# Will this change to a Trainium2 kernel pass its check?

The kernel runs 3 model parts in a row (bertb, ebf, cerebras) on the 8 cores of one Trainium2 chip. It is written with Tile and Bass and kept as a source tree under src/, which a build step joins into one file. The check builds it, runs it in the instruction-level simulator with the race detector on, and compares the outputs with a reference. The source before the change passes.

## The change

~~~diff
--- a/src/bertb/attend.py
+++ b/src/bertb/attend.py
@@ -31,15 +31,15 @@
     nc.vector.wait_ge(att["mx"], 3 * g + 3)
     if g >= 8:
         nc.vector.wait_ge(att["rw"], g - 7)
-    softmax.neg_max(nc, k.t["nm"][0:m, g % 8 : g % 8 + 1], k.t["pm"][0:m, 3 * g % 12 : 3 * g % 12 + 3], att["nm"])
+    softmax.neg_max(nc, k.t["nm"][0:m, g % 8, 64:65], k.t["pm"][0:m, 3 * g % 12 : 3 * g % 12 + 3], att["nm"])
 def turn(k, c, u):
     nc, att = k.nc, k.s.att
     m, g = units(c)[u][1], unit0(c) + u
     nc.tensor.wait_ge(att["nm"], g + 1)
     if u == 0 and c >= 2:
         nc.tensor.wait_ge(att["mv"], c - 1)
-    row = k.arena.bank(mix_bank(c), 1, m, 128 * u, row0=64)
-    nc.tensor.matmul(row, k.t["nm"][0:m, g % 8 : g % 8 + 1], k.t["ident"][0:m, 0:m], start=True, stop=True).then_inc(att["rw"], 1)
+    rows = k.arena.bank(mix_bank(c), 128, m, 128 * u)
+    nc.tensor.matmul(rows, k.t["nm"][0:m, g % 8], k.t["ident"][0:m, 0:m], start=True, stop=True).then_inc(att["rw"], 1)
 def row_copy(k, c):
     head, q0, nq = CHUNKS[c]
     k.nc.scalar.wait_ge(k.s.att["rw"], unit0(c + 1))
--- a/src/bertb/attend_order.py
+++ b/src/bertb/attend_order.py
@@ -29,6 +29,7 @@
     nc.vector.wait_ge(s.pe, n.pe)
     for edge in (slice(0, 4), slice(T - SEG0 + 4, T - SEG0 + 12)):
         nc.vector.memset(k.t["mixa"][:, edge], 0.0)
+    y.wait(nc.vector, project.columns(k, y))
     for j, piece in enumerate(PIECES[:EARLY]):
         run(k, (attend.score, *piece))
         if j % 2:
--- a/src/bertb/ffn.py
+++ b/src/bertb/ffn.py
@@ -111,10 +111,12 @@
             op = accumulate(k.nc, halves(k, i, DOWN[i])[b], [(t["hidT"][:, h, COLS[i]], part)], start=False, stop=h == 23)
         if h == 23 or (i == 0 and h % 6 == 5):
             y.up("pe", op)
-    def run(self, late_pads):
+    def run(self, late_pads, following):
         k, y, self.late_pads = self.k, self.y, late_pads
         for step, i, h in FLOW[3:]:
-            if step in ("project", "turn"):
+            if step == "next":
+                following()
+            elif step in ("project", "turn"):
                 getattr(self, step)(i)
             else:
                 getattr(self, step)(i, h)
--- a/src/bertb/plan.py
+++ b/src/bertb/plan.py
@@ -20,7 +20,6 @@
         ("own", [120, 2, D], BF16, 67136),
         ("gm_bm", [120, 2, D], BF16, 70208),
         ("pm", [128, 12], F32, 73280),
-        ("nm", [128, 16], BF16, 73344),
         ("bkq", [128, 3], F32, 73376),
         ("y0a", [128, 384], BF16, 73568),
         ("y0b", [120, D], BF16, 75104),
@@ -30,6 +29,7 @@
         ("mixa", [64, PAD - SEG0 + 4], BF16, 4096),
         ("send", [128, 8, LOC], BF16, 6688),
         ("rinv", [64, 512], F32, 9632),
+        ("nm", [128, 8, 128], BF16, 11712),
     ]
     ffn = [
         ("zhat1", [120, D], BF16, 13824),
@@ -43,6 +43,7 @@
     return hid | A.table(arena, A.WORK, A.END, first + over_xs + ffn)
 PROJECT_AT = 20
 TURN_AT, UP_AT = 16, 20
+NEXT_AT = 18
 BESIDE = 12
 def flow():
     out = [("vec", 1, 0), ("project", 1, 0), ("turn", 1, 0)]
@@ -54,12 +55,12 @@
         if x >= UP_AT:
             out += up0[(x - UP_AT) * BESIDE // (48 - UP_AT) : (x - UP_AT + 1) * BESIDE // (48 - UP_AT)]
     for h in range(24):
-        out += up0[BESIDE + h : BESIDE + h + 1] + [("down", 0, h)]
+        out += [("next", 0, 0)] * (h == NEXT_AT) + up0[BESIDE + h : BESIDE + h + 1] + [("down", 0, h)]
     return out
 def raises(step, tile, h):
     if step == "down":
         return int(h % 24 == 23 if tile else h % 6 == 5)
-    return {"vec": 3, "project": 1 + tile, "turn": 2, "up": 1}[step]
+    return {"vec": 3, "project": 1 + tile, "turn": 2, "next": 2, "up": 1}[step]
 PE_PROJECT, PE_ATTEND, PE_VEC = 1, 18, 21
 FLOW, AFTER = flow(), {}
 PE_END = PE_VEC
--- a/src/bertb/project.py
+++ b/src/bertb/project.py
@@ -29,11 +29,13 @@
         tile(k, y, tiles, i)
     heads = {"row": select(k, y, k.t["rows0"][0:1, B_KQV : B_KQV + 576].rearrange("p (i c) -> p i c", i=3), ("row", 48))}
     heads["k"] = select(k, y, k.t["wkqv"][:, 0], ("wk", 32))
+    warm(k, 6, 4)
     columns = biases(k, y, heads["row"])
     heads["q"] = select(k, y, k.t["wkqv"][:, 1], ("wq", 32))
     for engine in (k.nc.scalar, k.nc.vector):
         y.wait(engine, columns)
     chunk(k, y, tiles, 0, 0, heads["k"])
+    warm(k, 6, 3)
     chunk(k, y, tiles, 0, 1, heads["q"])
     for i in range(4, 10):
         tile(k, y, tiles, i)
@@ -126,6 +128,9 @@
     nc.gpsimd.tensor_tensor(halves[0], halves[0], halves[1], ALU.add).then_inc(s.pool, 1)
     nc.gpsimd.memset(k.t["send"][64:128], 0.0).then_inc(s.pool, 1)
     return n._replace(pool=n.pool + 7)
+def columns(k, y):
+    k.nc.vector.wait_ge(k.s.pe, PE_ATTEND)
+    return y.up("dve", k.nc.vector.memset(k.t["nm"][:], 0.0))
 def windows(tensor, first, width):
     rows, cols = tensor.shape
     return bass.AP(tensor, first, [[cols, rows], [32, 24], [1, width]])
--- a/src/ebf/attend.py
+++ b/src/ebf/attend.py
@@ -61,24 +61,26 @@
     def taps(self, g):
         self.done["taps", g] = conv.taps(self.k, self.y, g, 7, self.done["bank7"])
     def project(self, g):
-        self.done["project"] = conv.project(self.k, self.y, g, 7, self.done["bank7"])
+        self.done["project", g] = conv.project(self.k, self.y, g, 7, self.done["bank7"])
     def local(self, g):
-        if g in (0, 1, 2):
+        if g < 3:
             self.done["bank7"] = conv.gate(self.k, self.y, g, 7, self.done["taps", g])
-        elif g == 3:
-            self.done["bank7"] = conv.local(self.k, self.y, 0, 7, self.done["project"])
-    def begin(self, queries, bank4):
-        self.bank4 = bank4
+        elif g < 5:
+            self.done["bank7"] = conv.local(self.k, self.y, g - 3, 7, self.done["project", g - 3])
+    def begin(self, queries, bank4, gained):
+        self.bank4, self.done["bank7"] = bank4, gained
         self.y.wait(self.k.nc.tensor, queries)
         self.score(0)
+        self.taps(0)
         tables.load(self.k, tables.LOG_EXP)
         self.bias(0)
         self.bias(1)
         self.exponential(0)
     def run(self, gained):
         k, y, t = self.k, self.y, self.k.t
-        self.done["bank7"] = gained
-        steps = iter(ATTEND[1:])
+        self.local(0)
+        y.wait(k.nc.tensor, gained)
+        steps = iter(ATTEND[2:])
         for p in range(HEADS // 2 + 1):
             if 0 < p < HEADS // 2:
                 self.bias(2 * p)
@@ -91,7 +93,8 @@
             elif p:
                 self.copy(2 * p - 2)
                 self.copy(2 * p - 1)
-            self.local(p - 1)
+            if p:
+                self.local(p)
             if p < HEADS // 2:
                 self.exponential(2 * p + 1)
             for step, i in steps:
--- a/src/ebf/gate.py
+++ b/src/ebf/gate.py
@@ -72,10 +72,10 @@
         else:
             y.up("act", nc.scalar.activation(out=out, in_=src, func=ACT.Identity, bias=bias[c], scale=gain[c]))
     return y.at("dve"), y.at("pool"), y.at("act")
-def edges(k, y, gained):
-    t = k.t
+def edges(k, y, gained, chunks):
+    u, par = k.t["uT"][:, chunks], k.t["par"]
     y.wait(k.nc.vector, *gained)
     for side, edge in ((2, slice(0, 4)), (3, slice(LOC - 4, LOC))):
-        y.up("dve", k.nc.vector.tensor_scalar(t["uT"][:, :, edge], t["uT"][:, :, edge], t["par"][:, side : side + 1], None, ALU.mult))
+        y.up("dve", k.nc.vector.tensor_scalar(u[:, :, edge], u[:, :, edge], par[:, side : side + 1], None, ALU.mult))
     return y.at("dve")
 
--- a/src/ebf/hand.py
+++ b/src/ebf/hand.py
@@ -8,7 +8,6 @@
     nc.gpsimd.wait_ge(s.tx, 64)
     nc.gpsimd.wait_ge(s.dve, n.dve)
     nc.gpsimd.wait_ge(s.act, n.act)
-    exchange.gather(k, k.dram["y1_all"][:, :], x, "seg2", "R p f -> S (R p) f")
     norm.stats(nc, s, n.dve, halves(x), t["stat"], m, 0, EPS, t["par"], [(s.dve, n.dve), (s.act, n.act)])
     norm.apply(nc, s, n.dve + 4, n.pool + 1, t["xhat3"][:], x, t["stat"], m, 0)
     return n._replace(dve=n.dve + 5, pool=n.pool + 1)
@@ -26,5 +25,6 @@
     nc.gpsimd.wait_ge(s.dve, n.dve + 1)
     to, mine = t["hand_all"][:].rearrange("p r c q -> p r (c q)"), t["hand_own"][:].rearrange("p c q -> p (c q)")
     exchange.gather(k, to, mine, "hand", "R p f -> S p R f")
+    exchange.gather(k, k.dram["y1_all"][:, :], t["y1"][0:m, :], "seg2", "R p f -> S (R p) f")
     return n._replace(dve=n.dve + 1, pe=n.pe + 1)
 
--- a/src/ebf/merge.py
+++ b/src/ebf/merge.py
@@ -2,7 +2,7 @@
 from src.common.mm import accumulate, cols, pair
 from src.common.types import ACT, ALU
 from src.common.vec import column
-from src.ebf import conv, taps
+from src.ebf import taps
 from src.ebf.config import LOC, MID, OWN, near
 from src.ebf.plan import B_MERGE
 def project(k, y):
@@ -21,7 +21,6 @@
     taps.merge(k, y, 8, 12)
     y.wait(nc.scalar, turned[1])
     copied.append(y.up("act", nc.scalar.copy(flat(1), k.arena.bank16(1, 128, 3 * LOC))))
-    conv.local(k, y, 1, 5, conv.project(k, y, 1, 5, copied[0]))
     stream.arrived(nc.tensor, k.s, w)
     y.wait(nc.tensor, *copied)
     done = []
--- a/src/ebf/plan.py
+++ b/src/ebf/plan.py
@@ -5,20 +5,19 @@
 from src.common.types import BF16, F32
 from src.ebf.config import D, LOC, MID, OWN
 def attend_flow():
-    out = [("score", 0)]
+    out, local = [("score", 0), ("taps", 0)], [("taps", 1), ("taps", 2), ("project", 0), ("project", 1)]
     for p in range(6):
         out += [("product", 2 * p - 2)] * (p > 0) + [("turn", 2 * p)] + [("score", p + 1)] * (p < 5)
-        out += [(("taps", p), ("project", 0))[p == 3]] * (p < 4) + [("product", 2 * p - 1)] * (p > 0) + [("turn", 2 * p + 1)]
+        out += local[p : p + 1] + [("product", 2 * p - 1)] * (p > 0) + [("turn", 2 * p + 1)]
     return out + [("product", 10), ("product", 11)]
-PE_NORM = before.PE_END
-PE_KEYS = PE_NORM + 2
+PE_KEYS = before.PE_END
 PE_GATE = PE_KEYS + 8
 PE_QUERIES = PE_GATE + 27
 PE_ATTEND = PE_QUERIES + 6
 ATTEND = attend_flow()
 AFTER = {step: PE_ATTEND + i + 1 for i, step in enumerate(ATTEND)}
 PE_PROJECT = PE_ATTEND + len(ATTEND)
-PE_MERGE = PE_PROJECT + 9
+PE_MERGE = PE_PROJECT + 8
 PE_NORM_M = PE_MERGE + 5
 PE_UP = PE_NORM_M + 3
 PE_DOWN = PE_UP + 12
@@ -88,7 +87,7 @@
         bias(1),
     ]
     for b in range(2):
-        out.append(Unit(f"ebf_out{b}", [128, 6, D], by_chunks(rows("out", D * b, D * b + D), 3), PE_PROJECT + 3))
+        out.append(Unit(f"ebf_out{b}", [128, 6, D], by_chunks(rows("out", D * b, D * b + D), 3), AFTER["project", 1]))
     out.append(Unit("ebf_o", [128, 6, D], by_chunks(w("o", 0, D), 3), PE_MERGE))
     for b in range(2):
         out.append(Unit(f"ebf_merge{b}", [128, 6, D], by_chunks(rows("merge", D * b, D * b + D), 3), PE_NORM_M))
--- a/src/schedule.py
+++ b/src/schedule.py
@@ -37,8 +37,7 @@
             pid = consts.index(k)
             k.u.update(stream.place(arena, bertb_plan.units(ins) + ebf_plan.units(ins, dram["pbpad"], pid) + cer_plan.units(ins, pid)))
             first += [u.tensor[:] for u in k.u.values()]
-            n = bertb(k, pid)
-            n = ebf(k, n, pid)
+            n = ebf(k, *bertb(k, pid), pid)
         store(nc, tc, pid, [(outs[0][:, :], dram["y0"][:, :])])
         last = [x[:] for name, x in late.items() if name != "y2_all0"] + [t[name][:] for name in cer_plan.FROM_BEFORE]
         last += [u.tensor[:] for u in k.u.values() if u.name.startswith("cerebras")] + [arena.psum[:], dram["y1_all"][:]]
@@ -81,9 +80,12 @@
     stream.load(nc, s, units[2:upto])
     nc.sync.wait_ge(s.keys, exchange.ARRIVED)
     stream.load(nc, s, units[upto:])
-    flow.run(x1_pads)
-    n = norms.norm_m1(k, y.n, [bertb_plan.AFTER["down", 1, x] for x in (23, 47)])
-    return taps.select(k, n)
+    marks = []
+    def following():
+        y.n = taps.select(k, norms.norm_m1(k, y.n, [bertb_plan.AFTER["down", 1, x] for x in (23, 47)]))
+        marks.extend(norm_in.emit(k, y))
+    flow.run(x1_pads, following)
+    return y, marks
 def early_loads(k, pid):
     early = [u for u in k.u.values() if not u.after]
     step = lambda lo, hi: stream.load(k.nc, k.s, early[lo:hi])
@@ -98,10 +100,8 @@
     cer_load.columns(k, pid)
     load.own_last(k, pid)
     step(8, 11)
-def ebf(k, n, pid):
-    y = Tally(k, n)
-    h_a, h_g = norm_in.emit(k, y)
-    keys, values = ebf_project.keys_values(k, y, h_a)
+def ebf(k, y, normed, pid):
+    keys, values = ebf_project.keys_values(k, y, normed[0])
     ready = y.n.dve
     ebf_project.send(k, y, keys, values)
     n = y.n
@@ -117,9 +117,9 @@
     queries = y.at("act")
     gained = gate.gains(k, y, scaled)
     attention = ebf_attend.Attention(k, y, rows)
-    attention.begin(queries, scaled)
+    attention.begin(queries, scaled, gate.edges(k, y, gained[:1], slice(0, 7)))
     taps.late_pads(k, y, gained)
-    attention.run(gate.edges(k, y, gained))
+    attention.run(gate.edges(k, y, gained, slice(7, 12)))
     exchange.grant(k, "hand_free", dve=y.n.dve)
     output.send(k, y.n)
     y.n = cer_load.zero(k, y.n)
~~~

## Review

The diff moves the layer-end normalisation and the start of the second block into the FLOW list at step NEXT_AT, through a callback passed to run in src/bertb/ffn.py. This look opens that file to ask which banks the up and down steps of tile 0 use.

~~~text
$ cat -n src/bertb/ffn.py | sed -n '1,80p'
1	from src.bertb import norms
2	from src.bertb.config import LOC, WIDE
3	from src.bertb.plan import AFTER, ATT, B_DOWN, B_O, FLOW, PE_END
4	from src.common import hidden, stream, vec
5	from src.common.mm import accumulate, cols, pair
6	from src.common.types import ACT
7	from src.common.vec import column
8	from src.ebf import taps
9	COLS = (slice(0, 64), slice(64, WIDE))
10	TOKENS = (slice(0, 64), slice(64, LOC))
11	PROJECT, UP, DOWN = (1, 0), ((3, 5, 0, 2), (3, 4, 5, 0)), (4, 6)
12	EARLY = 6
13	def halves(k, i, bank):
14	    if i:
15	        return [pair(k.arena, bank, 128)[:, b] for b in range(2)]
16	    return [k.arena.bank(bank, 64, 384, row0=64 * b) for b in range(2)]
17	def pads(k, y):
18	    y.wait(k.nc.gpsimd, y.at("pool"))
19	    for name in ("recv", "hidT"):
20	        y.up("pool", k.nc.gpsimd.memset(k.t[name][:, :, LOC:], 0.0))
21	def late_pads(k, y):
22	    y.wait(k.nc.gpsimd, (k.s.pe, AFTER["turn", 1, 0]))
23	    return [y.up("pool", k.nc.gpsimd.memset(ap, 0.0)) for ap in (k.t["x1T"][:, :, LOC:], k.t["rows1"][:])]
24	class Flow:
25	    def __init__(self, k, y, pads):
26	        self.k, self.y, self.pads, self.free, self.there, self.bias = k, y, pads, {}, {}, cols(k.t["vec"], column("bertb_b_up"), 24)
27	    def beside(self):
28	        k, y = self.k, self.y
29	        out = {35: [self.vec], 37: [lambda: self.residual(1)], 42: [lambda: self.project(1)]}
30	        for c in range(EARLY):
31	            out.setdefault(36 + c, []).append(lambda c=c: taps.gate(k, y, c, c + 1))
32	        return out
33	    def vec(self):
34	        k, y = self.k, self.y
35	        k.nc.tensor.wait_ge(k.s.att["mx"], ATT["mx"])
36	        y.n = vec.transpose(k.nc, k.s, y.n, k.arena, k.t["vec_rows"], k.t["ident"], k.t["vec"], 2)
37	        self.free[2] = y.at("dve")
38	        taps.query_bias(k, y)
39	    def residual(self, i):
40	        k, t = self.k, self.k.t
41	        k.nc.tensor.wait_ge(k.s.first["own"], 64)
42	        k.nc.tensor.wait_ge(k.s.first["rows0"], 32)
43	        rows, m = ((64, 64), (120, 128))[i]
44	        for b, ps in enumerate(halves(k, i, PROJECT[i])):
45	            accumulate(k.nc, ps, [(t["ident"][0:rows, 0:m], t["own"][0:rows, i, 384 * b : 384 * b + 384])], stop=False)
46	        for b, ps in enumerate(halves(k, i, PROJECT[i])):
47	            accumulate(k.nc, ps, [(t["ones"][:, 0:m], t["rows0"][:, B_O + 384 * b : B_O + 384 * b + 384])], start=False, stop=False)
48	    def project(self, i):
49	        k, y, t = self.k, self.y, self.k.t
50	        wo = [k.u[f"bertb_wo{h}"] for h in range(2)]
51	        if i:
52	            for w in wo:
53	                stream.arrived(k.nc.tensor, k.s, w)
54	            y.wait(k.nc.tensor, self.pads)
55	        else:
56	            self.residual(0)
57	        for sem in (("mix0b", "mix0c"), ("mix0a",))[i]:
58	            k.nc.tensor.wait_ge(k.s.rx[sem], 16)
59	        marks, ps = [], halves(k, i, PROJECT[i])
60	        for r, b in [(r, b) for b in range(2) for r in range(8)] if i else [(r, b) for r in range(8) for b in range(2)]:
61	            w = wo[r % 2].tensor[:, r // 2, 384 * b : 384 * b + 384]
62	            op = accumulate(k.nc, ps[b], [(t["recv"][:, r, COLS[i]], w)], start=False, stop=r == 7)
63	            if r == 7 and (i or b):
64	                marks.append(y.up("pe", op))
65	        self.there["normed", i] = norms.norm_a1(k, y, marks) if i else norms.norm_a0(k, y)
66	    def turn(self, i):
67	        k, y = self.k, self.y
68	        self.there["x1T", i] = (norms.turn0, norms.turn1)[i](k, y, self.there["normed", i])
69	        self.free[2] = self.there["x1T", i][0]
70	        if i:
71	            self.free |= dict.fromkeys((3, 4, 5), (k.s.att["ex"], ATT["ex"]))
72	            self.free[0] = self.there["normed", 1][1]
73	    def up(self, i, h):
74	        k, y, t = self.k, self.y, self.k.t
75	        w = k.u[f"bertb_up{h // 6}"]
76	        if h == 0:
77	            y.wait(k.nc.tensor, *self.there["x1T", i])
78	        if i and h % 6 == 0:
79	            stream.arrived(k.nc.tensor, k.s, w)
80	        bank = UP[i][h % 4]
~~~

The lines printed show the tables DOWN = (4, 6) and UP = ((3, 5, 0, 2), (3, 4, 5, 0)), so the tile 0 down step holds bank 4 and the up steps of tile 0 use banks 3, 5, 0 and 2. Lines 80 onward are to show how the up results are released and how run ends.

~~~text
$ cat -n src/bertb/ffn.py | sed -n '80,130p'
80	        bank = UP[i][h % 4]
81	        ps = k.arena.bank(bank, 128, (64, 120)[i])
82	        weights = lambda c: w.tensor[:, c, 128 * (h % 6) : 128 * (h % 6) + 128]
83	        pairs = [(weights(c), t["x1T"][:, c, TOKENS[i]]) for c in range(6)]
84	        hidden.chunk(k, ps, pairs, self.free[bank], y.n.pe + 1, t["hidT"][:, h, TOKENS[i]], ACT.Gelu_apprx_tanh, self.bias[h])
85	        y.add(pe=1, act=1)
86	        self.free[bank] = self.there["hid", i, h] = y.at("act")
87	    def down_bias(self, i):
88	        k, t = self.k, self.k.t
89	        m = (64, 128)[i]
90	        if i:
91	            k.nc.tensor.wait_ge(k.s.att["mv"], ATT["mv"])
92	            self.y.wait(k.nc.tensor, self.late_pads)
93	        else:
94	            self.y.wait(k.nc.tensor, self.free[DOWN[0]])
95	        for b, ps in enumerate(halves(k, i, DOWN[i])):
96	            accumulate(k.nc, ps, [(t["ones"][:, 0:m], t["rows0"][:, B_DOWN + 384 * b : B_DOWN + 384 * b + 384])], stop=False)
97	        for c in range(3):
98	            for b, ps in enumerate(halves(k, i, DOWN[i])):
99	                accumulate(k.nc, ps[:, 128 * c : 128 * c + 128], [(t["x1T"][:, 3 * b + c, COLS[i]], t["ident"][:])], start=False, stop=False)
100	    def down(self, i, h):
101	        k, y, t = self.k, self.y, self.k.t
102	        if h == 0:
103	            self.down_bias(i)
104	        each, h = ([h // 24] if i else [0, 1]), h % 24
105	        w = k.u[f"bertb_down{h // 6}"]
106	        if each == [0] and h % 6 == 0:
107	            stream.arrived(k.nc.tensor, k.s, w)
108	        y.wait(k.nc.tensor, self.there["hid", i, h])
109	        for b in each:
110	            part = w.tensor[:, h % 6, 384 * b : 384 * b + 384]
111	            op = accumulate(k.nc, halves(k, i, DOWN[i])[b], [(t["hidT"][:, h, COLS[i]], part)], start=False, stop=h == 23)
112	        if h == 23 or (i == 0 and h % 6 == 5):
113	            y.up("pe", op)
114	    def run(self, late_pads):
115	        k, y, self.late_pads = self.k, self.y, late_pads
116	        for step, i, h in FLOW[3:]:
117	            if step in ("project", "turn"):
118	                getattr(self, step)(i)
119	            else:
120	                getattr(self, step)(i, h)
121	            if (step, i, h) == ("up", 1, 12):
122	                taps.gate(k, y, EARLY, 12)
123	        assert y.n.pe == PE_END
~~~

Independently of the release order, the diff calls norm_in.emit from the callback in src/schedule.py. Its file is opened to ask which banks it writes, which tiles it reads and which waits it puts on each engine.

~~~text
$ cat -n src/ebf/norm_in.py | sed -n '1,60p'
1	from src.common import norm, transpose
2	from src.common.mm import cols, halves
3	from src.common.vec import column
4	from src.ebf.config import EPS, LOC
5	def emit(k, y):
6	    nc, s, t = k.nc, k.s, k.t
7	    x = t["y0b"][:]
8	    y.wait(nc.vector, y.at("dve"))
9	    norm.stats(nc, s, y.n.dve, halves(x), t["stat"], LOC, 16, EPS, t["par"])
10	    norm.apply(nc, s, y.n.dve + 4, y.n.pool + 1, t["xhat"][:], x, t["stat"], LOC, 16)
11	    y.add(dve=5, pool=1)
12	    y.wait(nc.tensor, y.at("dve"))
13	    transpose.to_psum(nc, s, k.arena, t["xhat"], t["ident"], LOC, (0, 1))
14	    y.add(pe=2)
15	    nc.vector.wait_ge(s.pe, y.n.pe - 1)
16	    nc.scalar.wait_ge(s.pe, y.n.pe)
17	    marks = []
18	    for out, g, b in (("haT", "ebf_g_a", "ebf_b_a"), ("hgT", "ebf_g_g", "ebf_b_g")):
19	        outs = [t[out][:, c, :] for c in range(6)]
20	        gain, bias = cols(t["vec"], column(g), 6), cols(t["vec"], column(b), 6)
21	        transpose.out_dve(nc, s, k.arena, outs, gain, bias, LOC, 0)
22	        transpose.out_act(nc, s, k.arena, outs, gain, bias, LOC, 1)
23	        y.add(dve=3, act=3)
24	        marks.append((y.at("dve"), y.at("act")))
25	    return marks
~~~

Emit line 13 hands banks 0 and 1 to to_psum, and the PE wait just before it, at line 12, is for the vector count, while up steps of tile 0 use bank 0 at h % 4 == 2. The hidden.chunk release of that bank matters: this look prints src/common/hidden.py whole, to ask which engine reads the up result and under what wait.

~~~text
$ grep -rnE . src/common/hidden.py
1:from src.common.mm import accumulate
2:def chunk(k, ps, pairs, free, pe, out, func, bias):
3:    nc, s = k.nc, k.s
4:    accumulate(nc, ps, pairs, after=free).then_inc(s.pe, 1)
5:    nc.scalar.wait_ge(s.pe, pe)
6:    nc.scalar.activation(out=out, in_=ps, func=func, bias=bias).then_inc(s.act, 1)
~~~

The callback first calls norms.norm_m1 and taps.select, as the diff of src/schedule.py shows. Printing src/bertb/norms.py is to answer which engines run in its functions and which waits stand there.

~~~text
$ grep -rnE . src/bertb/norms.py
1:from src.bertb.config import EPS
2:from src.common import norm
3:from src.common.mm import cols, halves, pair
4:from src.common.types import ACT, ALU
5:from src.common.vec import column
6:def stats0(k, n, ps, shift):
7:    nc, s, stat = k.nc, k.s, k.t["stat"]
8:    nc.vector.bn_stats(out=stat[:, 0:6], in_=ps).then_inc(s.dve, 1)
9:    nc.vector.wait_ge(s.dve, n.dve + 1)
10:    nc.vector.tensor_copy(stat[0:64, 6:12], stat[64:128, 0:6]).then_inc(s.dve, 1)
11:    nc.vector.wait_ge(s.dve, n.dve + 2)
12:    two = stat[0:64, 0:12].rearrange("p (a b) -> p a b", a=2)
13:    nc.vector.bn_aggr(out=stat[0:64, norm.MEAN : norm.VAR + 1], in_=two).then_inc(s.dve, 1)
14:    norm.rstd(nc, s, n.dve + 3, stat, 64, 0, EPS, k.t["par"])
15:    if shift:
16:        norm.shift_op(nc, s, n.pool + 1, stat, 64, 0)
17:    nc.vector.wait_ge(s.pool, n.pool + 1 + shift)
18:    last = norm.SHIFT if shift else norm.RSTD
19:    nc.vector.tensor_copy(stat[64:128, norm.MEAN : last + 1], stat[0:64, norm.MEAN : last + 1]).then_inc(s.dve, 1)
20:def norm_a1(k, y, there):
21:    x1, t, out = pair(k.arena, 0, 120), k.t, halves(k.t["zhat1"][:])
22:    norm.stats(k.nc, k.s, y.n.dve, x1, t["stat"], 120, 16, EPS, k.t["par"], there)
23:    y.add(dve=4, pool=1)
24:    marks = []
25:    for b in range(2):
26:        norm.apply(k.nc, k.s, y.n.dve, y.n.pool, out[:, b], x1[:, b], t["stat"], 120, 16)
27:        y.add(dve=1)
28:        marks.append(y.at("dve"))
29:    return marks
30:def turn1(k, y, normed):
31:    nc, t = k.nc, k.t
32:    gain, bias = cols(t["vec"], column("bertb_g_a"), 6), cols(t["vec"], column("bertb_b_a"), 6)
33:    src = lambda c: k.arena.bank16(2 if c < 4 else 1, 128, 120, 120 * (c % 4))
34:    for c in range(6):
35:        if c % 3 == 0:
36:            y.wait(nc.tensor, normed[c // 3])
37:        op = nc.tensor.transpose(src(c), t["zhat1"][:, 128 * c : 128 * c + 128], t["ident"][0:120, 0:120])
38:        if c in (3, 5):
39:            y.wait(nc.vector if c == 3 else nc.scalar, y.up("pe", op))
40:    for c in range(6):
(100 lines in all)
~~~

The callback also contains taps.select from src/ebf/taps.py, between norm_m1 and norm_in. Printing that file's non-empty lines is to answer which banks and engines select uses and what it counts in the tally.

~~~text
$ grep -rnE . src/ebf/taps.py
1:from src.common.types import ALU
2:from src.common.vec import column
3:from src.ebf.config import LOC, OWN, own
4:from src.ebf.plan import PE_GATE
5:def query_bias(k, y):
6:    b_q = k.t["vec"][:, column("ebf_b_q") : column("ebf_b_q") + 6]
7:    y.wait(k.nc.vector, y.at("dve"))
8:    y.up("dve", k.nc.vector.tensor_scalar(b_q, b_q, 0.125, None, ALU.mult))
9:def gate(k, y, lo, hi):
10:    diagonals(k, y, "dg7", column("ebf_taps"), 7, range(lo, hi))
11:def merge(k, y, lo, hi):
12:    if lo == 0:
13:        mid = k.t["vec"][:, column("ebf_merge_taps") + 12 : column("ebf_merge_taps") + 24]
14:        y.wait(k.nc.vector, y.up("dve", k.nc.vector.tensor_scalar(mid, mid, 1.0, None, ALU.add)))
15:    diagonals(k, y, "dg3", column("ebf_merge_taps"), 3, range(lo, hi))
16:def select(k, n):
17:    k.nc.gpsimd.memset(k.t["ones_f"][:], 1.0).then_inc(k.s.pool, 1)
18:    for name, first in (("sel", OWN), ("ha_own", OWN), ("qT", LOC)):
19:        k.nc.gpsimd.memset(k.t[name][..., first:], 0.0).then_inc(k.s.pool, 1)
20:    k.nc.gpsimd.wait_ge(k.s.pool, n.pool + 4)
21:    k.nc.gpsimd.tensor_copy(k.t["sel"][:, 0:OWN].rearrange("p (g q) -> p g q", g=3), own(k.t["ident"][0:LOC, 0:LOC])).then_inc(k.s.pool, 1)
22:    return n._replace(pool=n.pool + 5)
23:def prob_rows(k, n):
24:    k.nc.gpsimd.wait_ge(k.s.pool, n.pool)
25:    k.nc.gpsimd.wait_ge(k.s.pe, PE_GATE + 12)
26:    k.nc.gpsimd.memset(k.t["prob"][96:128], 0.0).then_inc(k.s.pool, 1)
27:    k.nc.gpsimd.wait_ge(k.s.pool, n.pool + 1)
28:    return n._replace(pool=n.pool + 1)
29:def late_pads(k, y, gained):
30:    y.wait(k.nc.gpsimd, *gained)
31:    for name in ("mT", "hid1T"):
32:        y.up("pool", k.nc.gpsimd.memset(k.t[name][:, :, OWN:], 0.0))
33:def diagonals(k, y, out, first, taps, chunks):
34:    t, shape = k.t, [128, taps, 128]
35:    for c in chunks:
36:        tap = t["vec"][:, first + c : first + c + 12 * (taps - 1) + 1 : 12]
37:        eye = t["ident"][:].unsqueeze(1).broadcast_to(shape)
38:        y.up("dve", k.nc.vector.tensor_tensor(t[out][:, c], eye, tap.unsqueeze(2).broadcast_to(shape), ALU.mult))
~~~

src/common/hidden.py has the scalar engine read each up result, with the bank released by its activation; src/ebf/taps.py lines 16-22 are memsets and a copy on gpsimd. The norm_m1 lines stayed beyond the cut, so lines 40-100 are to show whether its waits order the Gelu read of bank 0 before the transposes.

~~~text
$ cat -n src/bertb/norms.py | sed -n '40,100p'
40	    for c in range(6):
41	        out = t["x1T"][:, c, 64:184]
42	        if c < 4:
43	            y.up("dve", nc.vector.tensor_scalar(out, src(c), gain[c], bias[c], ALU.mult, ALU.add))
44	        else:
45	            y.up("act", nc.scalar.activation(out=out, in_=src(c), func=ACT.Identity, bias=bias[c], scale=gain[c]))
46	    return y.at("dve"), y.at("act")
47	def norm_a0(k, y):
48	    x0 = k.arena.bank(1, 128, 384)
49	    y.wait(k.nc.vector, y.at("pe"))
50	    stats0(k, y.n, x0, True)
51	    y.add(dve=5, pool=2)
52	    y.wait(k.nc.scalar, y.at("dve"))
53	    norm.normalize(k.nc, k.s, k.t["zhat0"][:], x0, k.t["stat"], 128, 0)
54	    y.add(act=1)
55	    return y.at("act")
56	def turn0(k, y, normed):
57	    nc, t = k.nc, k.t
58	    gain, bias = cols(t["vec"], column("bertb_g_a"), 6), cols(t["vec"], column("bertb_b_a"), 6)
59	    src = lambda c, lo, n: k.arena.bank16((2, 2, 1)[c], 128, n, 128 * (c % 2) + lo)
60	    y.wait(nc.tensor, normed)
61	    for c in range(3):
62	        op = nc.tensor.transpose(src(c, 0, 128), t["zhat0"][:, 128 * c : 128 * c + 128], t["ident"][:])
63	        if c:
64	            y.wait(nc.vector if c == 1 else nc.scalar, y.up("pe", op))
65	    for c in range(3):
66	        for half in range(2):
67	            chunk = c + 3 * half
68	            out, ps = t["x1T"][:, chunk, 0:64], src(c, 64 * half, 64)
69	            if c < 2:
70	                y.up("dve", nc.vector.tensor_scalar(out, ps, gain[chunk], bias[chunk], ALU.mult, ALU.add))
71	            else:
72	                y.up("act", nc.scalar.activation(out=out, in_=ps, func=ACT.Identity, bias=bias[chunk], scale=gain[chunk]))
73	    return y.at("dve"), y.at("act")
74	def norm_m1(k, n, pe):
75	    nc, s, t = k.nc, k.s, k.t
76	    ps = pair(k.arena, 6, 120)
77	    nc.vector.wait_ge(s.first["bcast"], 32)
78	    norm.stats(nc, s, n.dve, ps, t["stat"], 120, 16, EPS, k.t["par"], [(s.pe, x) for x in pe])
79	    nc.vector.wait_ge(s.dve, n.dve + 4)
80	    scale(k, n._replace(dve=n.dve + 4, pool=n.pool + 1), halves(t["tmp1"][:]), ps, halves(t["gm_bm"][:, 0, :]), t["stat"][0:120, 16:32])
81	    nc.vector.scalar_tensor_tensor(
82	        t["y0b"][:], t["tmp1"][:], t["stat"][0:120, 16 + norm.RSTD : 17 + norm.RSTD], t["gm_bm"][:, 1, :], ALU.mult, ALU.add
83	    ).then_inc(s.dve, 1)
84	    return n._replace(dve=n.dve + 6, pool=n.pool + 1)
85	def norm_m0(k, n, pe):
86	    nc, s, t = k.nc, k.s, k.t
87	    ps = k.arena.bank(4, 128, 384)
88	    nc.vector.wait_ge(s.first["bcast0"], 64)
89	    nc.vector.wait_ge(s.pe, pe)
90	    stats0(k, n, ps, False)
91	    nc.vector.wait_ge(s.dve, n.dve + 5)
92	    scale(k, n._replace(dve=n.dve + 5, pool=n.pool + 1), t["tmp0"][:], ps, t["gm_bm0"][:, 0, :], t["stat"][:, 0:16])
93	    rstd = t["stat"][:, norm.RSTD : norm.RSTD + 1]
94	    nc.vector.scalar_tensor_tensor(t["y0a"][:], t["tmp0"][:], rstd, t["gm_bm0"][:, 1, :], ALU.mult, ALU.add).then_inc(s.dve, 1)
95	    return n._replace(dve=n.dve + 7, pool=n.pool + 1)
96	def scale(k, n, tmp, ps, gain, stat):
97	    nc, s = k.nc, k.s
98	    nc.vector.scalar_tensor_tensor(tmp, ps, stat[:, norm.MEAN : norm.MEAN + 1], gain, ALU.subtract, ALU.mult).then_inc(s.dve, 1)
99	    nc.vector.wait_ge(s.dve, n.dve + 1)
100	    nc.vector.wait_ge(s.pool, n.pool)
~~~

norm_in writes xhat, haT and hgT, as its lines 10 and 18 show, now ahead of down steps 18 to 23 of tile 0. The diff's plan for the second block in src/ebf/plan.py is opened to ask at what offsets these tiles lie.

~~~text
$ cat -n src/ebf/plan.py | sed -n '22,99p'
22	PE_NORM_M = PE_MERGE + 5
23	PE_UP = PE_NORM_M + 3
24	PE_DOWN = PE_UP + 12
25	PE_HAND = PE_DOWN + 2
26	PE_END = PE_HAND + 2
27	B_V, B_MERGE, B_DOWN = 0, 768, 1536
28	PB = 1552
29	def tensors(arena):
30	    diagonals = A.table(arena, A.DIAG, A.WORK, [("dg7", [128, 12, 7, 128], BF16, 0), ("dg3", [128, 12, 3, 128], BF16, 21504)])
31	    return diagonals | A.table(
32	        arena, A.WORK, A.END,
33	        [
34	            ("rows1", [128, 2304], BF16, 0),
35	            ("mixn", [128, D], BF16, 4608),
36	            ("mixT1", [128, 6, LOC], BF16, 6144),
37	            ("aT", [128, 12, LOC], BF16, 9632),
38	            ("uT", [128, 12, LOC], BF16, 12512),
39	            ("cT", [128, 12, LOC], BF16, 15392),
40	            ("sq", [128, 12, LOC], BF16, 18272),
41	            ("mean_g", [128, LOC], F32, 21152),
42	            ("var_g", [LOC, 2], F32, 21632),
43	            ("diag_g", [LOC, LOC], F32, 27840),
44	            ("gated", [128, 12, MID], BF16, 22112),
45	            ("pairT", [128, 12, MID], BF16, 24576),
46	            ("mT", [128, 12, 128], BF16, 15392),
47	            ("ones_f", [128, 128], F32, 74592),
48	            ("prob", [128, 2, D], BF16, 29344),
49	            ("probT", [128, 2, 6, 128], BF16, 32416),
50	            ("key_all", [128, 8, 6, OWN], BF16, 35648),
51	            ("value_all", [128, 6, D], BF16, 44864),
52	            ("xhat", [LOC, D], BF16, 54080),
53	            ("haT", [128, 6, LOC], BF16, 55616),
54	            ("hgT", [128, 6, LOC], BF16, 57056),
55	            ("key_own", [128, 6, OWN], BF16, 58496),
56	            ("value_own", [OWN, D], BF16, 59648),
57	            ("qT", [128, 6, 128], BF16, 61184),
58	            ("x2", [OWN, D], BF16, 65792),
59	            ("xhat2", [OWN, D], BF16, 67328),
60	            ("h2T", [128, 6, OWN], BF16, 68864),
61	            ("hid1T", [128, 12, 128], BF16, 18464),
62	            ("y1", [OWN, D], BF16, 61184),
63	            ("hand_all", [128, 8, 6, 32], BF16, 62720),
64	            ("max_sum", [LOC, 24], F32, 28320),
65	            ("biased", [LOC, 2, D], F32, 62720),
66	            ("sel", [LOC, 128], BF16, 74336),
67	            ("ha_own", [128, 6, 128], BF16, 68672),
68	            ("xhat3", [32, D], BF16, 54080),
69	            ("hand_own", [128, 6, 32], BF16, 58496),
70	        ],
71	    )
72	def units(ins, pbpad, pid):
73	    w = lambda name, c0, c1: ins[f"ebf_w_{name}"][:, c0:c1].rearrange("(k p) n -> p k n", p=128)
74	    rows = lambda name, r0, r1: ins[f"ebf_w_{name}"][r0:r1, :].rearrange("(k p) n -> p k n", p=128)
75	    def bias(b):
76	        window = lambda q, r, n: bass.AP(pbpad, pid * -32 + (224 + 256 * q + r + 6 * b * PB), [[1, n], [PB, 6], [1, D]])
77	        parts = [(slice(40 * q + r, 40 * q + r + n), window(q, r, n)) for q in range(3) for r, n in ((0, 32), (32, 8))]
78	        return Unit(f"ebf_bias{b}", [LOC, 6, D], parts, AFTER[(("score", 3), ("turn", 11))[b]])
79	    part = lambda b, done, *own: Unit(f"ebf_in{b}", [128, 6, D], by_chunks(w("in", D * b, D * b + D), 3), PE_GATE + done, *own)
80	    values, attended = before.PE_VEC, before.AFTER["turn", 1, 0]
81	    out = [
82	        Unit("ebf_k", [128, 6, D], by_chunks(w("k", 0, D), 3), PE_KEYS + 7),
83	        part(2, 6, (A.WORK + 15392, values)),
84	        part(3, 12, (A.WORK + 24608, values)),
85	        Unit("ebf_v", [128, 6, D], by_chunks(w("v", 0, D), 3), PE_GATE, (A.WORK + 4608, attended)),
86	        bias(0), part(0, 19), part(1, 26),
87	        Unit("ebf_q", [128, 6, D], by_chunks(w("q", 0, D), 3), PE_ATTEND),
88	        bias(1),
89	    ]
90	    for b in range(2):
91	        out.append(Unit(f"ebf_out{b}", [128, 6, D], by_chunks(rows("out", D * b, D * b + D), 3), PE_PROJECT + 3))
92	    out.append(Unit("ebf_o", [128, 6, D], by_chunks(w("o", 0, D), 3), PE_MERGE))
93	    for b in range(2):
94	        out.append(Unit(f"ebf_merge{b}", [128, 6, D], by_chunks(rows("merge", D * b, D * b + D), 3), PE_NORM_M))
95	    for b in range(2):
96	        out.append(Unit(f"ebf_up{b}", [128, 6, D], by_chunks(w("mup", D * b, D * b + D), 3), PE_UP + 6 * b + 6))
97	    for b in range(2):
98	        out.append(Unit(f"ebf_down{b}", [128, 6, D], by_chunks(rows("mdown", D * b, D * b + D), 3), PE_HAND))
99	    return out
~~~

For overlaps the first block's table in src/bertb/plan.py is needed too, since the diff moves nm there to offset 11712 with 2048 bytes. This look asks which tiles surround nm and where hidT lies.

~~~text
$ cat -n src/bertb/plan.py | sed -n '1,80p'
1	from concourse import bass
2	from src.bertb.config import D, HALF, LOC, SEG0, T, WIDE
3	from src.common import arena as A
4	from src.common.stream import Unit, by_chunks
5	from src.common.types import BF16, F32
6	PAD = T + 8
7	def tensors(arena):
8	    first = [
9	        ("xs", [128, 10, D], BF16, 0),
10	        ("xT", [128, 6, PAD], BF16, 15360),
11	        ("wkqv", [128, 3, 6, 192], BF16, 30816),
12	        ("ka", [128, T], BF16, 42336),
13	        ("kb", [128, T], BF16, 44896),
14	        ("qa", [128, T], BF16, 47456),
15	        ("qbn", [64, PAD], BF16, 50016),
16	        ("qb", [128, 8 * HALF], BF16, 52608),
17	        ("vab", [128, 10, 2, 128], BF16, 54080),
18	        ("recv", [128, 8, WIDE], BF16, 59200),
19	        ("rows0", [128, 2112], BF16, 62272),
20	        ("own", [120, 2, D], BF16, 67136),
21	        ("gm_bm", [120, 2, D], BF16, 70208),
22	        ("pm", [128, 12], F32, 73280),
23	        ("nm", [128, 16], BF16, 73344),
24	        ("bkq", [128, 3], F32, 73376),
25	        ("y0a", [128, 384], BF16, 73568),
26	        ("y0b", [120, D], BF16, 75104),
27	    ]
28	    over_xs = [
29	        ("pt", [128, 4, 512], BF16, 0),
30	        ("mixa", [64, PAD - SEG0 + 4], BF16, 4096),
31	        ("send", [128, 8, LOC], BF16, 6688),
32	        ("rinv", [64, 512], F32, 9632),
33	    ]
34	    ffn = [
35	        ("zhat1", [120, D], BF16, 13824),
36	        ("gm_bm0", [128, 2, 384], BF16, 33856),
37	        ("x1T", [128, 6, WIDE], BF16, 55616),
38	        ("tmp1", [120, D], F32, 57920),
39	        ("tmp0", [128, 384], F32, 62752),
40	        ("zhat0", [128, 384], BF16, 67136),
41	    ]
42	    hid = A.table(arena, A.DIAG, A.WORK, [("hidT", [128, 24, WIDE], BF16, 21504)])
43	    return hid | A.table(arena, A.WORK, A.END, first + over_xs + ffn)
44	PROJECT_AT = 20
45	TURN_AT, UP_AT = 16, 20
46	BESIDE = 12
47	def flow():
48	    out = [("vec", 1, 0), ("project", 1, 0), ("turn", 1, 0)]
49	    up0 = [("up", 0, h) for h in range(24)]
50	    for h in range(24):
51	        out += [("project", 0, 0)] * (h == PROJECT_AT) + [("up", 1, h)]
52	    for x in range(48):
53	        out += [("turn", 0, 0)] * (x == TURN_AT) + [("down", 1, x)]
54	        if x >= UP_AT:
55	            out += up0[(x - UP_AT) * BESIDE // (48 - UP_AT) : (x - UP_AT + 1) * BESIDE // (48 - UP_AT)]
56	    for h in range(24):
57	        out += up0[BESIDE + h : BESIDE + h + 1] + [("down", 0, h)]
58	    return out
59	def raises(step, tile, h):
60	    if step == "down":
61	        return int(h % 24 == 23 if tile else h % 6 == 5)
62	    return {"vec": 3, "project": 1 + tile, "turn": 2, "up": 1}[step]
63	PE_PROJECT, PE_ATTEND, PE_VEC = 1, 18, 21
64	FLOW, AFTER = flow(), {}
65	PE_END = PE_VEC
66	for item in FLOW:
67	    PE_END += raises(*item)
68	    AFTER[item] = PE_END
69	ATT = {"sc": 48, "mx": 48, "nm": 16, "rw": 16, "rc": 5, "st": 50, "ex": 50, "av": 50, "mv": 5}
70	B_KQV, B_O, B_DOWN = 0, 576, 1344
71	def units(ins):
72	    wo, up, down = ins["bertb_w_o"], ins["bertb_w_up"], ins["bertb_w_down"]
73	    lo, hi = slice(0, 64), slice(64, 128)
74	    out = []
75	    for h in range(2):
76	        a = bass.AP(wo, 128 * h * D, [[D, 64], [192 * D, 4], [1, D]])
77	        b = bass.AP(wo, 64 * D, [[D, 64], [192 * D, 4], [1, D]])
78	        out.append(Unit(f"bertb_wo{h}", [128, 4, D], [(lo, a), (hi, b)], AFTER["project", 0, 0]))
79	    for b in range(4):
80	        src = up[:, 768 * b : 768 * b + 768].rearrange("(k p) n -> p k n", p=128)
~~~

The plans put the last bank 0 up step, h = 22, beside down step 10, and the callback before down step 18; norm_m1 waits for down 1 counts. On PE the printed waits reach hid 17 and, through free[2], hid 19. Does to_psum in src/common/transpose.py wait for Gelu 22 itself?

~~~text
$ grep -rnE . src/common/transpose.py
1:from src.common.types import ACT, ALU
2:def to_psum(nc, s, arena, x, ident, m, banks):
3:    for k in range(6):
4:        op = nc.tensor.transpose(arena.bank16(banks[k // 3], 128, m, m * (k % 3)), x[0:m, 128 * k : 128 * k + 128], ident[0:m, 0:m])
5:        if k % 3 == 2:
6:            op.then_inc(s.pe, 1)
7:def out_dve(nc, s, arena, outs, gain, bias, m, bank):
8:    for k in range(3):
9:        nc.vector.tensor_scalar(outs[k], arena.bank16(bank, 128, m, m * k), gain[k], bias[k], ALU.mult, ALU.add).then_inc(s.dve, 1)
10:def out_act(nc, s, arena, outs, gain, bias, m, bank):
11:    for k in range(3, 6):
12:        nc.scalar.activation(out=outs[k], in_=arena.bank16(bank, 128, m, m * (k - 3)), func=ACT.Identity, bias=bias[k], scale=gain[k]).then_inc(s.act, 1)
~~~

The other path from Gelu 22 to the transposes could run through the vector or gpsimd engine inside norm.stats, which norm_m1 and norm_in call, or norm.apply, which norm_in calls. Printing src/common/norm.py is to answer whether either of those functions waits on the scalar engine's count or has that engine do part of the work.

~~~text
$ grep -rnE . src/common/norm.py
1:from src.common.types import ACT, ALU
2:MEAN, VAR, RSTD, SHIFT = 12, 13, 14, 15
3:REGION = 16
4:def stats(nc, s, dve, x, stat, m, base, eps, par, there=()):
5:    st = stat[0:m, base : base + 12].rearrange("p (a b) -> p a b", a=2)
6:    for i in range(2):
7:        if there:
8:            nc.vector.wait_ge(*there[i])
9:        nc.vector.bn_stats(out=st[:, i, :], in_=x[:, i, :]).then_inc(s.dve, 1)
10:    nc.vector.wait_ge(s.dve, dve + 2)
11:    nc.vector.bn_aggr(out=stat[0:m, base + MEAN : base + VAR + 1], in_=st).then_inc(s.dve, 1)
12:    rstd(nc, s, dve + 3, stat, m, base, eps, par)
13:def rstd(nc, s, dve, stat, m, base, eps, par):
14:    col = lambda c: stat[0:m, base + c : base + c + 1]
15:    nc.vector.wait_ge(s.dve, dve)
16:    nc.vector.tensor_scalar(col(VAR), col(VAR), eps, None, ALU.add).then_inc(s.dve, 1)
17:    nc.gpsimd.wait_ge(s.dve, dve + 1)
18:    nc.gpsimd.tensor_tensor(col(RSTD), col(VAR), par[0:m, 4:5], ALU.pow).then_inc(s.pool, 1)
19:def shift_op(nc, s, pool, stat, m, base):
20:    col = lambda c: stat[0:m, base + c : base + c + 1]
21:    nc.gpsimd.wait_ge(s.pool, pool)
22:    nc.gpsimd.tensor_scalar(col(SHIFT), col(MEAN), col(RSTD), -1.0, ALU.mult, ALU.mult).then_inc(s.pool, 1)
23:def apply(nc, s, dve, pool, out, x, stat, m, base):
24:    col = lambda c: stat[0:m, base + c : base + c + 1]
25:    nc.vector.wait_ge(s.dve, dve)
26:    nc.vector.wait_ge(s.pool, pool)
27:    nc.vector.tensor_scalar(out, x, col(MEAN), col(RSTD), ALU.subtract, ALU.mult).then_inc(s.dve, 1)
28:def normalize(nc, s, out, x, stat, m, base):
29:    col = lambda c: stat[0:m, base + c : base + c + 1]
30:    nc.scalar.activation(out=out, in_=x, func=ACT.Identity, bias=col(SHIFT), scale=col(RSTD)).then_inc(s.act, 1)
~~~

The widened turn matmul of the diff now writes all 128 rows of the mix bank instead of row 64, an open hazard of its own. Reading src/bertb/attend.py is to answer which bank mix_bank gives, who reads the rows after the turn, and which product restarts them.

~~~text
$ cat -n src/bertb/attend.py | sed -n '1,80p'
1	from concourse import bass
2	from src.bertb.config import SEG0, T
3	from src.common import softmax
4	from src.common.mm import accumulate
5	from src.common.types import ACT, ALU, AX
6	CHUNKS = (("a", 512, 512), ("a", 1024, 256), ("b", 256, 480), ("a", 0, 512), ("b", 0, 256))
7	KEYS = ((0, 512), (512, 512), (1024, 256))
8	N_KEY = T // 128
9	N_UNIT = sum(-(-q // 128) for _, _, q in CHUNKS)
10	RING = 4
11	def units(c):
12	    _, q0, nq = CHUNKS[c]
13	    return [(q0 + u, min(128, nq - u)) for u in range(0, nq, 128)]
14	def unit0(c):
15	    return sum(len(units(i)) for i in range(c))
16	def mix_bank(c):
17	    return 7 - c % 2
18	def score(k, c, u, piece):
19	    nc, att = k.nc, k.s.att
20	    head, (q, m) = CHUNKS[c][0], units(c)[u]
21	    key, n = KEYS[piece]
22	    j = 3 * (unit0(c) + u) + piece
23	    ps = k.arena.bank(j % 3, m, n)
24	    pair = (k.t[f"q{head}"][:, q : q + m], k.t[f"k{head}"][:, key : key + n])
25	    accumulate(nc, ps, [pair], after=(att["mx"], j - 2) if j >= 3 else None).then_inc(att["sc"], 1)
26	    nc.vector.wait_ge(att["sc"], j + 1)
27	    nc.vector.tensor_reduce(k.t["pm"][0:m, j % 12 : j % 12 + 1], ps, AX.X, ALU.max).then_inc(att["mx"], 1)
28	def negate(k, c, u):
29	    nc, att = k.nc, k.s.att
30	    m, g = units(c)[u][1], unit0(c) + u
31	    nc.vector.wait_ge(att["mx"], 3 * g + 3)
32	    if g >= 8:
33	        nc.vector.wait_ge(att["rw"], g - 7)
34	    softmax.neg_max(nc, k.t["nm"][0:m, g % 8 : g % 8 + 1], k.t["pm"][0:m, 3 * g % 12 : 3 * g % 12 + 3], att["nm"])
35	def turn(k, c, u):
36	    nc, att = k.nc, k.s.att
37	    m, g = units(c)[u][1], unit0(c) + u
38	    nc.tensor.wait_ge(att["nm"], g + 1)
39	    if u == 0 and c >= 2:
40	        nc.tensor.wait_ge(att["mv"], c - 1)
41	    row = k.arena.bank(mix_bank(c), 1, m, 128 * u, row0=64)
42	    nc.tensor.matmul(row, k.t["nm"][0:m, g % 8 : g % 8 + 1], k.t["ident"][0:m, 0:m], start=True, stop=True).then_inc(att["rw"], 1)
43	def row_copy(k, c):
44	    head, q0, nq = CHUNKS[c]
45	    k.nc.scalar.wait_ge(k.s.att["rw"], unit0(c + 1))
46	    k.nc.scalar.copy(k.t[f"q{head}"][64:65, q0 : q0 + nq], k.arena.bank(mix_bank(c), 1, nq, row0=64)).then_inc(k.s.att["rc"], 1)
47	def turned(k, e):
48	    nc, att = k.nc, k.s.att
49	    c, i = e // N_KEY, e % N_KEY
50	    head, q0, nq = CHUNKS[c]
51	    if i == 0:
52	        nc.tensor.wait_ge(att["rc"], c + 1)
53	    keys, queries = k.t[f"k{head}"][:, 128 * i : 128 * i + 128], k.t[f"q{head}"][:, q0 : q0 + nq]
54	    accumulate(nc, k.arena.bank(3 + e % 3, 128, nq), [(keys, queries)], after=(att["ex"], e - 2) if e >= 3 else None).then_inc(att["st"], 1)
55	def exponential(k, c, i):
56	    nc, att = k.nc, k.s.att
57	    nq, e = CHUNKS[c][2], N_KEY * c + i
58	    nc.scalar.wait_ge(att["st"], e + 1)
59	    if e >= RING:
60	        nc.scalar.wait_ge(att["av"], e - RING + 1)
61	    nc.scalar.activation(out=k.t["pt"][:, e % RING, 0:nq], in_=k.arena.bank(3 + e % 3, 128, nq), func=ACT.Exp).then_inc(att["ex"], 1)
62	def product(k, c, i):
63	    nc, att = k.nc, k.s.att
64	    head, _, nq = CHUNKS[c]
65	    e = N_KEY * c + i
66	    values, exps = k.t["vab"][:, i, "ab".index(head), :], k.t["pt"][:, e % RING, 0:nq]
67	    accumulate(
68	        nc, k.arena.bank(mix_bank(c), 128, nq), [(values, exps)], start=i == 0, stop=i == N_KEY - 1, after=(att["ex"], e + 1)
69	    ).then_inc(att["av"], 1)
70	def log_sum(k, y, c):
71	    nc, att, t = k.nc, k.s.att, k.t
72	    nq = CHUNKS[c][2]
73	    nc.scalar.wait_ge(att["av"], N_KEY * (c + 1))
74	    if c:
75	        nc.scalar.wait_ge(att["mv"], c)
76	    return y.up("act", nc.scalar.activation(out=t["rinv"][:, 0:nq], in_=k.arena.bank(mix_bank(c), 64, nq, row0=64), func=ACT.Ln))
77	def inverse(k, y, c, log):
78	    rinv = k.t["rinv"][:, 0 : CHUNKS[c][2]]
79	    y.wait(k.nc.scalar, log)
80	    return y.up("act", k.nc.scalar.activation(out=rinv, in_=rinv, func=ACT.Exp, scale=-1.0))
~~~

The lines of src/common/transpose.py 2-6 and src/common/norm.py 4-27 gave the answer: no wait on the scalar engine's count stands in to_psum, stats, rstd or apply. In src/bertb/attend.py lines 35-69 the wider turn precedes the products of its chunk. What result does the check give for the transposes into bank 0?

## Verdict

1. The change runs norm_m1, taps.select and norm_in.emit before down step 18 of tile 0, instead of after run; it also widens nm and reorders conv work in the second block.
2. Bank 0: ffn.py line 11 and line 80 give it to up steps of tile 0 with h % 4 == 2, last h = 22. With BESIDE = 12 that step stands before down step 10. hidden.py lines 5-6 let the scalar engine read it in the Gelu.
3. Before, down steps 18 to 23 waited for hid 18 to 23 (ffn.py line 108), so PE had waited for Gelu 22 before norm_in wrote banks 0 and 1.
4. Now PE has waited for hid 17 (down 17) and hid 19 (free[2], up 23). norm_in.py line 12 adds a vector count. norm_m1 waits for down 1 and "bcast"; norm.py and transpose.py hold no scalar wait. Nothing printed orders Gelu 22 before the first transpose into bank 0.
5. haT and hgT (55616, 57056) overlie x1T; its PE readers, up 23 and the down bias, precede the transposes. This overlap is closed.
6. nm, 11712 + 2048 = 13760, ends before zhat1 at 13824; ebf_v (4608) waits for turn 1. The turn restarts the bank before its products and waits "mv". The widened turn is closed there.
7. Still open, unread: the users of banks 6 and 7 before attention, warm(k, 6, ...), the memset of nm against xs, and the conv reordering. Step 4 weighs most: a data race.

Forecast: data race.

## The check

~~~text
tile_stack_bertb_ebf_cerebras.py: 49 modules, 2320 lines
E   concourse.bass_interp.WorkerRaceCondition: Worker process crashed during simulation: 1 (exit code 1), 2 (exit code 1), 3 (exit code 1), 4 (exit code 1), 5 (exit code 1), 6 (exit code 1), 7 (exit code 1), 8 (exit code 1)
E   Worker 1 raised bass_rust.PsumBankConflict: PSUM bank conflict (core 0): PE WRITE(psum) and the earlier Activation READ(psum) both use PSUM bank 0, partitions 0-31, and nothing orders them: the earlier instruction is Activation instruction #135 and engine PE is only synchronized with Activation instructions through #132. Two engines may not access one 2048-byte PSUM bank within the same 32-partition quadrant at the same time, reads included and whether or not their bytes overlap (here partitions 0-127 on Activation and 0-127 on PE): the bank is one single-ported RAM per partition and the hardware does not arbitrate. On trn2 the NEFF runs to completion and NRT reports TRAINIUM_NC_ERROR_TYPE_PSUM_COLLISION (NRT_EXEC_COMPLETED_WITH_ERR, code 1004), a colliding read can return corrupted data and a colliding Activation or DVE write is mostly dropped; measured for every pairing of a PE write, an Activation read or write and a DVE read or write in one block, clean across quadrants and across banks. Order the two with a semaphore wait, or put them on different banks. (neuron-cc's schedul
E   Prior Instruction I-1967 : ACT Activation wait:S[pe]>=81 out=[dt.bfloat16@timed_kernel/hidT_104_set+4224:[[4608, 128], [1, 64]]] in=[dt.float32@psum_set:[[4096, 128], [1, 64]], dt.float32@timed_kernel/vec_97_set+22:[[384, 128], [1, 1]], 1, 0] func=ActivationFunctionType.Gelu_apprx_tanh  update:S[act]++1 layer=timed_kernel
E   Current Instruction I-2035 :  PE Matmult wait:S[dve]>=74 out=[dt.bfloat16@psum_set:[[8192, 128], [1, 120]]] in=[dt.bfloat16@timed_kernel/ident_94_set:[[128, 120], [1, 120]], dt.bfloat16@timed_kernel/xhat_153_set:[[768, 120], [1, 128]]] start_tensor_calc=True stop_tensor_calc=True is_transpose=True tile_size=(128, 128) tile_position=(0, 0)  layer=timed_kernel
E   Prior READ AP: PhysicalAccessPattern(ap=[[4096, 128], [1, 64]], offset=0, dtype=dt.float32, dynamic_ap_info=None, memref='psum', memsetref='psum_set', shape_register=None, bass_ap=None)
E   Current WRITE AP: PhysicalAccessPattern(ap=[[8192, 128], [1, 120]], offset=0, dtype=dt.bfloat16, dynamic_ap_info=None, memref='psum', memsetref='psum_set', shape_register=None, bass_ap=None)
E   Prior Instruction Traceback:
E     File "test_sim_stack_bertb_ebf_cerebras.py", line 1161, in test_tile_stack_bertb_ebf_cerebras
E       _rtest()
E     File "test_sim_stack_bertb_ebf_cerebras.py", line 867, in test_tile_stack_bertb_ebf_cerebras
E       _ret = tile_stack_bertb_ebf_cerebras_kernel(tc, ins, outs)
E     File "src/main.py:15, in tile_stack_bertb_ebf_cerebras_kernel
E       schedule__run(tc, ins, outs)
E     File "src/schedule.py:40, in schedule__run
E       n = schedule__ebf(k, *schedule__bertb(k, pid), pid)
E     File "src/schedule.py:87, in schedule__bertb
E       flow.run(x1_pads, following)
E     File "src/bertb/ffn.py:122, in run
E       getattr(self, step)(i, h)
E     File "src/bertb/ffn.py:84, in up
E       common_hidden__chunk(k, ps, pairs, self.free[bank], y.n.pe + 1, t["hidT"][:, h, bertb_ffn__TOKENS[i]], common_types__ACT.Gelu_apprx_tanh, self.bias[h])
E     File "src/common/hidden.py:6, in common_hidden__chunk
E       nc.scalar.activation(out=out, in_=ps, func=func, bias=bias).then_inc(s.act, 1)
E   Current Instruction Traceback:
E     File "test_sim_stack_bertb_ebf_cerebras.py", line 1161, in test_tile_stack_bertb_ebf_cerebras
E       _rtest()
E     File "test_sim_stack_bertb_ebf_cerebras.py", line 867, in test_tile_stack_bertb_ebf_cerebras
E       _ret = tile_stack_bertb_ebf_cerebras_kernel(tc, ins, outs)
E     File "src/main.py:15, in tile_stack_bertb_ebf_cerebras_kernel
E       schedule__run(tc, ins, outs)
E     File "src/schedule.py:40, in schedule__run
E       n = schedule__ebf(k, *schedule__bertb(k, pid), pid)
E     File "src/schedule.py:87, in schedule__bertb
E       flow.run(x1_pads, following)
E     File "src/bertb/ffn.py:118, in run
E       following()
E     File "src/schedule.py:86, in following
E       marks.extend(ebf_norm_in__emit(k, y))
E     File "src/ebf/norm_in.py:13, in ebf_norm_in__emit
E       common_transpose__to_psum(nc, s, k.arena, t["xhat"], t["ident"], ebf_config__LOC, (0, 1))
E     File "src/common/transpose.py:4, in common_transpose__to_psum
E       op = nc.tensor.transpose(arena.bank16(banks[k // 3], 128, m, m * (k % 3)), x[0:m, 128 * k : 128 * k + 128], ident[0:m, 0:m])
E   (The other workers' errors are in this exception's `raised`, and on stderr.)
1 failed
~~~

## Finding the cause

The check gave a PSUM conflict on bank 0 between a Gelu read and a transpose write, the pair the review named. The release of bank 0 is held in self.free[0] at src/bertb/ffn.py line 86. Does a wait of PE for that release ahead of the callback cure the race and leave the rest of the check clean?

The message names a PE transpose write and an earlier Activation read in PSUM bank 0: the Gelu of src/common/hidden.py line 6, reached from Flow.up, and to_psum, reached from norm_in.emit. Scalar instruction 135 is unordered, and PE is synchronized through 132. The last bank 0 chunk is up h = 22, and PE had waited for hid 19 through free[2] at up 23: 22 - 19 = 3 = 135 - 132. The down steps 18 to 23, whose waits for hid 22 and 23 formerly preceded the transposes, now follow them, because NEXT_AT = 18 in src/bertb/plan.py puts the callback first. The vector count before the transposes does not cover Gelu 22. The cure is to wait for self.free[0] on PE before following().

~~~diff
--- a/src/bertb/ffn.py
+++ b/src/bertb/ffn.py
@@ -115,6 +115,7 @@
         k, y, self.late_pads = self.k, self.y, late_pads
         for step, i, h in FLOW[3:]:
             if step == "next":
+                y.wait(k.nc.tensor, self.free[0])
                 following()
             elif step in ("project", "turn"):
                 getattr(self, step)(i)
~~~

The bank 0 conflict should disappear, since PE then waits for Gelu 22 before the first transpose, and the wait adds no cycle because that Gelu depends on an earlier up step. The check likely passes; the conv reordering and the warm calls on bank 6 were not read and remain the main doubt.

~~~text
tile_stack_bertb_ebf_cerebras.py: 49 modules, 2321 lines
Relative error of output 0 in the simulator: 3.541e-03
Relative error of output 1 in the simulator: 5.659e-03
Relative error of output 2 in the simulator: 6.470e-03
1 passed
~~~

## Why

NEXT_AT = 18 in src/bertb/plan.py puts norm_in.emit ahead of down steps 18 to 23 of tile 0. Its first transposes write PSUM bank 0, which up step 22 of that tile had filled and its Gelu in src/common/hidden.py reads. PE formerly waited for that Gelu at down step 22; in the changed order it had waited through hid 19, and the vector count before the transposes did not cover Gelu 22. The check reported a PsumBankConflict on bank 0, with Activation instruction 135 unordered and PE synchronized through 132. A PE wait for self.free[0] before following() was the one edit, and the check then passed.

In these runs, the transposes into bank 0 passed where PE had first waited for Gelu 22, by down step 22 or by free[0], and failed where neither wait preceded them.

Read before the verdict: src/bertb/ffn.py:1-80, src/bertb/ffn.py:80-130, src/ebf/norm_in.py:1-60, src/bertb/norms.py:40-100, src/ebf/plan.py:22-99, src/bertb/plan.py:1-80, src/bertb/attend.py:1-80.
